# Will this change to a Trainium2 kernel pass its check?

The kernel runs 3 model parts in a row (whispe, codegen350, persimmon) on the 8 cores of one Trainium2 chip. It is written with Tile and Bass and kept as a source tree under src/, which a build step joins into one file. The check builds it, runs it in the instruction-level simulator with the race detector on, and compares the outputs with a reference. The source before the change passes.

## The change

~~~diff
--- a/src/codegen350/ffn.py
+++ b/src/codegen350/ffn.py
@@ -5,13 +5,12 @@
 from src.common.stream import landed
 NUMBER = {(0, 0): 12, (1, 0): 14, (1, 1): 16, (0, 1): 18}
 GELUS = {0: (14, 20), 1: (16, 18)}
-def up(K, b, pair):
-    mem = K.mem
+def up(K, b, pair, tiles=(0, 1)):
     if (b, pair) == (0, 0):
         for j in range(4):
             K.pe.wait_ge(*landed(K, load(f"wu{j}")))
-    for e in range(2):
-        ffn.up(K, NUMBER[b, pair] + e, 2 * pair + e, mem.wu2, CHUNKS, lambda c: quadnorm.gathered(K, b, c))
+    for e in tiles:
+        ffn.up(K, NUMBER[b, pair] + e, 2 * pair + e, K.mem.wu2, CHUNKS, lambda c: quadnorm.gathered(K, b, c))
 def gelu(K, b, pair):
     K.act.wait_ge(K.sem.dn, 12)
     for e in range(2):
@@ -43,6 +42,8 @@
     S, mem, i = K.sem, K.mem, ROUND[b]
     if (n, T) == (0, 0):
         K.pe.wait_ge(S.mg, i + 1)
+    if (i, n, T) == (3, 1, 0):
+        K.pe.wait_ge(S.ex, 24)
     hidden, mixed_rows = terms(K, b)
     ffn.down(K, i, n, T, mixed_rows if n == 0 else hidden + mixed_rows, start=n > 0)
     sent = [((S.sent_p0, 64), (S.sent_p1, 32))[b]] if n == 0 else []
@@ -50,7 +51,4 @@
 def deal(K, b, n):
     S, mem, i, half = K.sem, K.mem, ROUND[b], slice(512 * n, 512 * n + 512)
     ffn.deal(K, i, n, mem.pe[:, b, :, half], mem.part[:, b, :, half], S.r_p[i][n], (S.sent_p0, S.sent_p1)[b])
-def wait_pieces(K):
-    K.pe.wait_ge(K.sem.ea, 8)
-    K.pe.wait_ge(K.sem.ev, 8)
 
--- a/src/common/attention.py
+++ b/src/common/attention.py
@@ -12,13 +12,12 @@
         return min(2 * b + 2, self.keys // 128) if self.causal else self.keys // 128
     def first(self, b, k):
         return max(0, 128 * k - 256 * b) if self.causal else 0
-def score_half(K, A, r, b, T, banks=None):
+def score_half(K, A, r, b, T, banks=None, after=None):
     S, m, banks = K.sem, K.mem, banks or A.score_banks
     q0 = 256 * b + 128 * T
     top = q0 + 128 if A.causal else A.keys
     out = [m.bank(banks[h], 2 if A.keys > 512 else 1) for h in range(2)]
-    if banks == A.score_banks:
-        K.pe.wait_ge(S.mx, 4 * r + 2 * T)
+    K.pe.wait_ge(S.mx, 4 * r + 2 * T if after is None else after)
     spans = [(k, min(top, k + 512)) for k in range(0, top, 512)]
     for k0, k1 in spans:
         for h in range(2):
@@ -30,14 +29,16 @@
         for h in range(2):
             K.pe.matmul(out[h][:, q0:top], lhsT=m.ident[:], rhs=m.mask_qk[:], start=False, stop=True).then_inc(S.sc, 1)
     K.dve.wait_ge(S.sc, 4 * r + 2 * T + 2)
-    n = banks[1] - banks[0]
-    both = m.bank(banks[0], 2 * n).rearrange("q (h k) -> q h k", h=2)[:, :, 0:top]
+    width = 1024 if A.keys > 512 else 512
+    step = (banks[1] - banks[0]) * 512 // width
+    first = banks[0] * 512 // width
+    both = m.psum[:].rearrange("q (x k) -> q x k", k=width)[:, first : first + step + 1 : step, 0:top]
     K.dve.tensor_reduce(out=m.mcol[:, r % 2, T::2], in_=both, axis=AX.X, op=ALU.max, negate=True).then_inc(S.mx, 2)
 def maxima_row(K, A, r, b, bank=None):
     S, m, n = K.sem, K.mem, A.piece0[r]
-    out = m.bank(bank or 4 + n % 2).bitcast(BF)[64:65, 0:512]
+    out = m.bank(4 + n % 2 if bank is None else bank).bitcast(BF)[64:65, 0:512]
     K.pe.wait_ge(S.mx, 4 * r + 4)
-    if n >= 2 and not bank:
+    if n >= 2 and bank is None:
         K.pe.wait_ge(S.ex, n - 1)
     for i in range(4):
         ins = K.pe.transpose(out[:, 128 * i : 128 * i + 128], m.mcol[:, r % 2, i : i + 1], m.ident[:])
--- a/src/common/quadnorm.py
+++ b/src/common/quadnorm.py
@@ -2,7 +2,7 @@
 from src.common.kit import ALU, BF, EPS
 DV0 = 12
 def chain_bank(K, q):
-    return K.mem.bank(7 if q < 3 else 6)
+    return K.mem.bank(7 if q in (0, 2) else 6)
 def read(K, q, src):
     S, st, mv = K.sem, K.mem.stat[:, q, :], K.mem.mv[:, q, :]
     K.dve.bn_stats(out=st, in_=src).then_inc(S.dv, 1)
--- a/src/persimmon/loads.py
+++ b/src/persimmon/loads.py
@@ -1,7 +1,7 @@
 from src.common.exchange import HERE
 from src.common.kit import row
 FREE = 10
-BEHIND = (("r_mix0", 2), ("r_mix1", 2), ("r_h0", 2), ("r_h1", 2), ("r_h2", 2), ("r_p01", 2), ("r_h3", 2), ("r_h4", 8))
+BEHIND = (("r_mix0", 3), ("r_mix1", 3), ("r_h4", 16))
 def loads(K):
     S, m, w = K.sem, K.mem, lambda n: K.ins["persimmon_" + n]
     wu = w("w_up").rearrange("(f j p u) n -> p (f j) u n", f=2, j=4, u=2)
--- a/src/schedule.py
+++ b/src/schedule.py
@@ -58,7 +58,7 @@
     attention.score_half(K, A, 0, 0, 0)
     K.pe.wait_ge(K.sem.qe, 9)
     consts.warm(K, 8, 4)
-    attention.score_half(K, A, 0, 0, 1, banks=(4, 6))
+    attention.score_half(K, A, 0, 0, 1, banks=(4, 6), after=0)
     attention.maxima_row(K, A, 0, 0)
     attention.score_half(K, A, 1, 1, 0)
     vectors.later_vectors(K)
@@ -85,39 +85,39 @@
                 if b == 0:
                     K.pe.wait_ge(K.sem.colv, 2)
                 attention.maxima_row(K, A, b + 1, b + 1, bank=7)
-            if b == 2 and k == 0:
-                quadnorm.combine(K, 0)
-                oproj.finish(K, 0)
-            if b == 2 and k == 3:
-                quadnorm.turn(K, 0, 0)
-            if b and k == 4:
-                oproj.turn(K, b - 1)
-            if b and k == 5:
-                oproj.project(K, b - 1)
+            if (b, k) == (2, 2):
+                oproj.turn(K, 0)
+            if (b, k) == (2, 3):
+                oproj.project(K, 0)
         attention.values(K, A, b, b, 4)
         attention.values(K, A, b, b, 5)
         if b == 0:
             exchange.wait_hello(K)
         oproj.deal_mix(K, b)
+def whispe_ffn(K):
+    quadnorm.combine(K, 0)
+    oproj.finish(K, 0)
+    oproj.turn(K, 1)
+    quadnorm.turn(K, 0, 0)
+    oproj.project(K, 1)
     quadnorm.combine(K, 1)
-    consts.warm(K, 16, 0)
-def whispe_ffn(K):
+    oproj.finish(K, 1)
+    consts.warm(K, 12, 0)
     for m in range(4):
         ffn1.up(K, 0, m)
         if m == 1:
-            oproj.finish(K, 1)
+            quadnorm.turn(K, 1, 1)
+            oproj.turn(K, 2)
         if m == 2:
-            quadnorm.turn(K, 1, 1)
-    oproj.turn(K, 2)
+            oproj.project(K, 2)
     ffn1.down_first(K, 0)
-    oproj.project(K, 2)
+    quadnorm.combine(K, 2)
+    oproj.finish(K, 2)
     pieces1(K, 0)
     deal1(K, 0)
-    quadnorm.combine(K, 2)
-    oproj.finish(K, 2)
     for m in range(4):
         ffn1.up(K, 1, m)
-        if m == 1:
+        if m == 0:
             quadnorm.turn(K, 2, 2)
     ffn1.down_first(K, 1)
     pieces1(K, 1)
@@ -144,52 +144,66 @@
         ffn1.deal(K, b, n)
 def codegen(K):
     A = second.HEADS
-    heads2(K, 0)
+    qkv2.project(K, 0)
+    qkv2.take(K, 0)
     quadnorm.turn(K, 4, 1)
+    qkv2.rotate(K, 0)
+    qkv2.turn_values(K, 0)
+    ffn2.up(K, 0, 0)
+    ffn2.gelu(K, 0, 0)
+    K.pool.wait_ge(*quadnorm.arrived(K, 4))
     deal1(K, 2)
+    heads2(K, 1)
     out1.send(K, 0)
     out1.send(K, 1)
-    ffn2.up(K, 0, 0)
-    ffn2.gelu(K, 0, 0)
-    heads2(K, 1)
     for pair in range(2):
         ffn2.up(K, 1, pair)
         ffn2.gelu(K, 1, pair)
     K.act.preload_act_table_set("exp_and_others")
     qkv2.wait_heads(K)
     attention.score_half(K, A, 3, 1, 0)
-    ffn2.up(K, 0, 1)
+    ffn2.up(K, 0, 1, tiles=(0,))
     attention.score_half(K, A, 3, 1, 1)
+    ffn2.up(K, 0, 1, tiles=(1,))
+    attention.maxima_row(K, A, 3, 1)
     out1.add(K, 2)
-    attention.maxima_row(K, A, 3, 1)
-    for k in range(4):
-        attention.piece(K, A, 3, 1, k)
-        if k:
-            attention.values(K, A, 3, 1, k - 1)
+    attention.piece(K, A, 3, 1, 0)
+    attention.piece(K, A, 3, 1, 1)
+    K.pe.wait_ge(K.sem.ge, 18)
+    K.pe.wait_ge(K.sem.yq, 3)
+    attention.score_half(K, A, 4, 0, 0, banks=(0, 6))
+    attention.piece(K, A, 3, 1, 2)
+    attention.values(K, A, 3, 1, 0)
+    attention.piece(K, A, 3, 1, 3)
+    attention.values(K, A, 3, 1, 1)
+    attention.score_half(K, A, 4, 0, 1, banks=(0, 6))
+    attention.values(K, A, 3, 1, 2)
     attention.values(K, A, 3, 1, 3)
     ffn2.mixed(K, 1)
+    attention.maxima_row(K, A, 4, 0, bank=0)
     ffn2.down_first(K, 1)
+    attention.piece(K, A, 4, 0, 0)
+    attention.piece(K, A, 4, 0, 1)
     ffn2.turn_mix(K, 1)
     pieces2(K, 1)
     out1.send(K, 2)
-    ffn2.wait_pieces(K)
-    attention.score_half(K, A, 4, 0, 0)
-    attention.score_half(K, A, 4, 0, 1)
-    attention.maxima_row(K, A, 4, 0)
-    out2.add(K, 1)
-    norm3.read(K)
-    attention.piece(K, A, 4, 0, 0)
-    attention.piece(K, A, 4, 0, 1)
-    quadnorm.combine(K, 5)
-    norm3.finish(K)
     attention.values(K, A, 4, 0, 0)
     attention.values(K, A, 4, 0, 1)
     ffn2.mixed(K, 0)
-    quadnorm.turn(K, 5, 2)
-    ffn2.turn_mix(K, 0)
     ffn2.gelu(K, 0, 1)
     ffn2.down_first(K, 0)
-    pieces2(K, 0)
+    ffn2.turn_mix(K, 0)
+    out2.add(K, 1)
+    norm3.read(K)
+    for T in range(2):
+        ffn2.down(K, 0, 0, T)
+    quadnorm.combine(K, 5)
+    norm3.finish(K)
+    ffn2.down(K, 0, 1, 0)
+    quadnorm.turn(K, 5, 2)
+    ffn2.down(K, 0, 1, 1)
+    for n in range(2):
+        ffn2.deal(K, 0, n)
     out2.send(K, 1)
 def heads2(K, b):
     qkv2.project(K, b)
--- a/src/whispe/oproj.py
+++ b/src/whispe/oproj.py
@@ -11,11 +11,13 @@
     deal_tokens(K, m.mixg[:, b], m.mix[:, b], S.r_mix[b])
 def turn(K, b):
     S, m = K.sem, K.mem
-    out = m.bank(7).bitcast(BF)[:, 640:896]
-    if b:
-        K.pe.wait_ge(S.hs, b)
+    out = quadnorm.chain_bank(K, b).bitcast(BF)[:, 640:896]
+    if b == 0:
+        K.pe.wait_ge(S.mq, 3)
+    elif b == 1:
+        K.pe.wait_ge(S.mix, 3)
     else:
-        K.pe.wait_ge(S.mq, 3)
+        K.pe.wait_ge(S.hs, 1)
     K.pe.wait_ge(S.r_mix[b], HERE)
     for s in range(8):
         ins = K.pe.transpose(out[:, 32 * s : 32 * s + 32], m.mixg[:, b, s, :], m.ident[0:32, 0:32])
@@ -23,7 +25,7 @@
     K.dve.wait_ge(S.mt, b + 1)
     K.dve.tensor_copy(out=m.mixgT[:, b % 2], in_=out.rearrange("p (s t) -> p s t", s=8)).then_inc(S.mg, 1)
 def project(K, b):
-    S, m, out = K.sem, K.mem, K.mem.bank(7)[:, 0:256]
+    S, m, out = K.sem, K.mem, quadnorm.chain_bank(K, b)[:, 0:256]
     if b == 0:
         for j in range(4):
             K.dve.wait_ge(*landed(K, load(f"xq{j}")))
~~~

## Review

The diff moves the turns, projections and chain banks of the whispe output projection and reorders src/schedule.py. In which order does the old schedule around those hunks issue the work that the change moves?

~~~text
$ cat -n src/schedule.py | sed -n '45,124p'
45	    for i in (4, 5):
46	        norm_in.normalize(K, i)
47	        norm_in.turn(K, i)
48	    qkv.project(K, 1)
49	    norm_in.gain(K, 2)
50	    keep(K, 1)
51	    qkv.project(K, 2)
52	    keep(K, 2)
53	    exchange.hello(K)
54	    tables.widen(K)
55	    K.pe.wait_ge(K.sem.hev, 20)
56	    K.pe.wait_ge(K.sem.hevv, 4)
57	    K.pe.wait_ge(K.sem.qe, 8)
58	    attention.score_half(K, A, 0, 0, 0)
59	    K.pe.wait_ge(K.sem.qe, 9)
60	    consts.warm(K, 8, 4)
61	    attention.score_half(K, A, 0, 0, 1, banks=(4, 6))
62	    attention.maxima_row(K, A, 0, 0)
63	    attention.score_half(K, A, 1, 1, 0)
64	    vectors.later_vectors(K)
65	    tables.turn(K)
66	    K.pe.wait_ge(K.sem.aug, 12)
67	def stats(K, b):
68	    for i in (2 * b, 2 * b + 1):
69	        norm_in.stats(K, i)
70	def keep(K, b):
71	    for x in range(3):
72	        qkv.keep(K, b, x)
73	def whispe_rounds(K):
74	    A = first.HEADS
75	    ahead = {(0, 1): (1, 1), (0, 4): (2, 0), (1, 1): (2, 1)}
76	    for b in range(3):
77	        for k in range(6):
78	            attention.piece(K, A, b, b, k)
79	            if k >= 2:
80	                attention.values(K, A, b, b, k - 2)
81	            if (b, k) in ahead:
82	                r, T = ahead[b, k]
83	                attention.score_half(K, A, r, r, T)
84	            if (b, k) in ((0, 5), (1, 3)):
85	                if b == 0:
86	                    K.pe.wait_ge(K.sem.colv, 2)
87	                attention.maxima_row(K, A, b + 1, b + 1, bank=7)
88	            if b == 2 and k == 0:
89	                quadnorm.combine(K, 0)
90	                oproj.finish(K, 0)
91	            if b == 2 and k == 3:
92	                quadnorm.turn(K, 0, 0)
93	            if b and k == 4:
94	                oproj.turn(K, b - 1)
95	            if b and k == 5:
96	                oproj.project(K, b - 1)
97	        attention.values(K, A, b, b, 4)
98	        attention.values(K, A, b, b, 5)
99	        if b == 0:
100	            exchange.wait_hello(K)
101	        oproj.deal_mix(K, b)
102	    quadnorm.combine(K, 1)
103	    consts.warm(K, 16, 0)
104	def whispe_ffn(K):
105	    for m in range(4):
106	        ffn1.up(K, 0, m)
107	        if m == 1:
108	            oproj.finish(K, 1)
109	        if m == 2:
110	            quadnorm.turn(K, 1, 1)
111	    oproj.turn(K, 2)
112	    ffn1.down_first(K, 0)
113	    oproj.project(K, 2)
114	    pieces1(K, 0)
115	    deal1(K, 0)
116	    quadnorm.combine(K, 2)
117	    oproj.finish(K, 2)
118	    for m in range(4):
119	        ffn1.up(K, 1, m)
120	        if m == 1:
121	            quadnorm.turn(K, 2, 2)
122	    ffn1.down_first(K, 1)
123	    pieces1(K, 1)
124	    deal1(K, 1)
~~~

The old order is printed: turn and project of group b-1 stood at piece 4 and 5 of groups 1 and 2, with combine(0) at line 89; the diff regroups them. From the oproj hunks: which banks and waits do turn, project and finish use?

~~~text
$ cat -n src/whispe/oproj.py | sed -n '1,60p'
1	from src.common import quadnorm
2	from src.common.attention import mix
3	from src.common.exchange import HERE, deal_tokens
4	from src.common.kit import ALU, BF, quarter, rows_of
5	from src.common.stream import landed
6	from src.whispe.config import HEADS, load
7	def deal_mix(K, b):
8	    S, m = K.sem, K.mem
9	    mix(K, HEADS, b, b)
10	    K.pool.wait_ge(S.mix, b + 1)
11	    deal_tokens(K, m.mixg[:, b], m.mix[:, b], S.r_mix[b])
12	def turn(K, b):
13	    S, m = K.sem, K.mem
14	    out = m.bank(7).bitcast(BF)[:, 640:896]
15	    if b:
16	        K.pe.wait_ge(S.hs, b)
17	    else:
18	        K.pe.wait_ge(S.mq, 3)
19	    K.pe.wait_ge(S.r_mix[b], HERE)
20	    for s in range(8):
21	        ins = K.pe.transpose(out[:, 32 * s : 32 * s + 32], m.mixg[:, b, s, :], m.ident[0:32, 0:32])
22	    ins.then_inc(S.mt, 1)
23	    K.dve.wait_ge(S.mt, b + 1)
24	    K.dve.tensor_copy(out=m.mixgT[:, b % 2], in_=out.rearrange("p (s t) -> p s t", s=8)).then_inc(S.mg, 1)
25	def project(K, b):
26	    S, m, out = K.sem, K.mem, K.mem.bank(7)[:, 0:256]
27	    if b == 0:
28	        for j in range(4):
29	            K.dve.wait_ge(*landed(K, load(f"xq{j}")))
30	    K.pe.wait_ge(S.mg, b + 1)
31	    for j in range(4):
32	        K.pe.matmul(out[rows_of(j)], lhsT=m.ones[0:1, 0:32], rhs=m.bo1[0:1, quarter(j)], start=True, stop=False)
33	    for s in range(8):
34	        if b == 0 and s % 2 == 0:
35	            K.pe.wait_ge(*landed(K, load(f"wo{s // 2}")))
36	        for j in range(4):
37	            ins = K.pe.matmul(out[rows_of(j)], lhsT=m.mixgT[:, b % 2, s, :], rhs=m.wo1[:, s, quarter(j)], start=False, stop=s == 7)
38	    ins.then_inc(S.zp, 1)
39	    K.dve.wait_ge(S.zp, b + 1)
40	    K.dve.tensor_tensor(out=m.z[:, b, :], in0=out, in1=m.xq[:, b, :], op=ALU.add).then_inc(S.zc, 1)
41	    K.dve.wait_ge(S.zc, b + 1)
42	    quadnorm.read(K, b, m.z[:, b, :])
43	def finish(K, b):
44	    m = K.mem
45	    if b == 0:
46	        K.dve.wait_ge(K.sem.tq4, 2)
47	    quadnorm.finish(K, b, m.z[:, b, :], m.tableq[:, 0, :], m.tableq[:, 1, :])
~~~

The schedule lines gave the order of the calls but not the contents of quadnorm, whose chain_bank the diff changes for group 1. Which writers and readers use chain_bank, and which semaphores order combine, turn and finish?

~~~text
$ cat -n src/common/quadnorm.py | sed -n '1,80p'
1	from src.common.exchange import HERE, gather
2	from src.common.kit import ALU, BF, EPS
3	DV0 = 12
4	def chain_bank(K, q):
5	    return K.mem.bank(7 if q < 3 else 6)
6	def read(K, q, src):
7	    S, st, mv = K.sem, K.mem.stat[:, q, :], K.mem.mv[:, q, :]
8	    K.dve.bn_stats(out=st, in_=src).then_inc(S.dv, 1)
9	    K.dve.wait_ge(S.dv, DV0 + 4 * q + 1)
10	    K.dve.bn_aggr(out=mv, in_=st).then_inc(S.dv, 1)
11	    K.dve.wait_ge(S.dv, DV0 + 4 * q + 2)
12	    K.dve.scalar_tensor_tensor(out=mv[:, 1:2], in0=mv[:, 0:1], scalar=mv[:, 0:1], in1=mv[:, 1:2], op0=ALU.mult, op1=ALU.add).then_inc(S.cmb, 1)
13	def combine(K, q):
14	    S, m = K.sem, K.mem
15	    K.pe.wait_ge(S.cmb, q + 1)
16	    K.pe.matmul(chain_bank(K, q)[:, 256:258], lhsT=m.quad[:].rearrange("k j t -> k (j t)"), rhs=m.mv[:, q, :], start=True, stop=True).then_inc(S.cmo, 1)
17	def finish(K, q, src, gain=None, bias=None):
18	    S, m = K.sem, K.mem
19	    mom = chain_bank(K, q)[:, 256:258]
20	    cent, out, var, rstd = m.cent[:, q % 2, :], m.hq[:, q % 2, :], m.var[:, q : q + 1], m.rstd[:, q : q + 1]
21	    K.dve.wait_ge(S.cmo, q + 1)
22	    K.dve.tensor_scalar(out=var, in0=mom[:, 0:1], scalar1=mom[:, 0:1], scalar2=mom[:, 1:2], op0=ALU.mult, op1=ALU.subtract).then_inc(S.dv, 1)
23	    K.dve.wait_ge(S.dv, DV0 + 4 * q + 3)
24	    K.dve.tensor_scalar(out=var, in0=var, scalar1=-1.0, scalar2=EPS, op0=ALU.mult, op1=ALU.add).then_inc(S.vr, 1)
25	    K.pool.wait_ge(S.vr, q + 1)
26	    K.pool.tensor_tensor(out=rstd, in0=var, in1=m.half[:], op=ALU.pow).then_inc(S.pw, 1)
27	    if gain is not None:
28	        K.dve.scalar_tensor_tensor(out=cent, in0=src, scalar=mom[:, 0:1], in1=gain, op0=ALU.subtract, op1=ALU.mult).then_inc(S.dv, 1)
29	        K.dve.wait_ge(S.dv, DV0 + 4 * q + 4)
30	    K.dve.wait_ge(S.pw, q + 1)
31	    if q >= 2:
32	        K.dve.wait_ge(S.tq, q - 1)
33	    if gain is not None:
34	        K.dve.scalar_tensor_tensor(out=out, in0=cent, scalar=rstd, in1=bias, op0=ALU.mult, op1=ALU.add).then_inc(S.hq, 1)
35	    else:
36	        K.dve.tensor_scalar(out=out, in0=src, scalar1=mom[:, 0:1], scalar2=rstd, op0=ALU.subtract, op1=ALU.mult).then_inc(S.hq, 1)
37	def turn(K, q, slot):
38	    S, m = K.sem, K.mem
39	    out = chain_bank(K, q).bitcast(BF)[:, 640:896]
40	    K.pe.wait_ge(S.hq, q + 1)
41	    for u in range(2):
42	        t = K.pe.transpose(out[:, 128 * u : 128 * u + 128], m.hq[:, q % 2, u:256:2], m.ident[:])
43	    t.then_inc(S.tq, 1)
44	    K.act.wait_ge(S.tq, q + 1)
45	    K.act.copy(out=m.hT[:, q, :], in_=out).then_inc(S.hs, 1)
46	    K.pool.wait_ge(S.hs, q + 1)
47	    gather(K, m.every[:, slot], m.hT[:, q, :], S.r_h[q])
48	def gathered(K, slot, c):
49	    j, u = divmod(c, 2)
50	    at = 32 * (4 * u + j)
51	    return K.mem.every[:, slot, :, at : at + 32]
52	def arrived(K, q):
53	    return K.sem.r_h[q], HERE
~~~

Banks: oproj turn and chain turn share bfloat16 columns 640:896, project 0:256, moments 256:258; group 1 now moves all of these to bank 6. Hazards: bank 6 still held by attention or ffn, bank 0 and 6 score halves, BEHIND loads. Which banks and waits does attention use?

~~~text
$ cat -n src/common/attention.py | sed -n '1,80p'
1	from dataclasses import dataclass
2	from src.common.kit import ACT, ALU, AX, BF, block, heads
3	SCALE = 0.125
4	@dataclass(frozen=True)
5	class Attention:
6	    keys: int
7	    causal: bool
8	    piece0: dict
9	    score_banks: tuple
10	    mix_bank: int
11	    def chunks(self, b):
12	        return min(2 * b + 2, self.keys // 128) if self.causal else self.keys // 128
13	    def first(self, b, k):
14	        return max(0, 128 * k - 256 * b) if self.causal else 0
15	def score_half(K, A, r, b, T, banks=None):
16	    S, m, banks = K.sem, K.mem, banks or A.score_banks
17	    q0 = 256 * b + 128 * T
18	    top = q0 + 128 if A.causal else A.keys
19	    out = [m.bank(banks[h], 2 if A.keys > 512 else 1) for h in range(2)]
20	    if banks == A.score_banks:
21	        K.pe.wait_ge(S.mx, 4 * r + 2 * T)
22	    spans = [(k, min(top, k + 512)) for k in range(0, top, 512)]
23	    for k0, k1 in spans:
24	        for h in range(2):
25	            last = not A.causal and k1 == top
26	            ins = K.pe.matmul(out[h][:, k0:k1], lhsT=m.qn[heads(h), q0 : q0 + 128], rhs=m.kn[heads(h), k0:k1], start=True, stop=not A.causal or k1 < top)
27	            if last:
28	                ins.then_inc(S.sc, 1)
29	    if A.causal:
30	        for h in range(2):
31	            K.pe.matmul(out[h][:, q0:top], lhsT=m.ident[:], rhs=m.mask_qk[:], start=False, stop=True).then_inc(S.sc, 1)
32	    K.dve.wait_ge(S.sc, 4 * r + 2 * T + 2)
33	    n = banks[1] - banks[0]
34	    both = m.bank(banks[0], 2 * n).rearrange("q (h k) -> q h k", h=2)[:, :, 0:top]
35	    K.dve.tensor_reduce(out=m.mcol[:, r % 2, T::2], in_=both, axis=AX.X, op=ALU.max, negate=True).then_inc(S.mx, 2)
36	def maxima_row(K, A, r, b, bank=None):
37	    S, m, n = K.sem, K.mem, A.piece0[r]
38	    out = m.bank(bank or 4 + n % 2).bitcast(BF)[64:65, 0:512]
39	    K.pe.wait_ge(S.mx, 4 * r + 4)
40	    if n >= 2 and not bank:
41	        K.pe.wait_ge(S.ex, n - 1)
42	    for i in range(4):
43	        ins = K.pe.transpose(out[:, 128 * i : 128 * i + 128], m.mcol[:, r % 2, i : i + 1], m.ident[:])
44	    ins.then_inc(S.mr, 1)
45	    K.act.wait_ge(S.mr, r + 1)
46	    K.act.copy(out=m.qa[64:65, :, block(b)], in_=out.rearrange("o (h q) -> o h q", h=2)).then_inc(S.mq, 1)
47	def piece(K, A, r, b, k):
48	    S, m, n, f = K.sem, K.mem, A.piece0[r] + k, A.first(b, k)
49	    bank = m.bank(4 + n % 2)
50	    if k == 0:
51	        K.pe.wait_ge(S.mq, r + 1)
52	    if n >= 2:
53	        K.pe.wait_ge(S.ex, n - 1)
54	    diagonal = A.causal and 128 * k >= 256 * b
55	    K.pe.matmul(bank[:, 0:256], lhsT=m.ident[:], rhs=m.qn[:, 0:256], start=True, stop=True)
56	    for h in range(2):
57	        at = 256 * h + f
58	        ins = K.pe.matmul(bank[:, at : 256 * h + 256], lhsT=m.ka[:, h, 128 * k : 128 * k + 128], rhs=m.qa[:, h, 256 * b + f : 256 * b + 256], start=True, stop=not diagonal)
59	        if diagonal:
60	            ins = K.pe.matmul(bank[:, at : at + 128], lhsT=m.ident[:], rhs=m.mask_kq[:], start=False, stop=True)
61	    ins.then_inc(S.s2, 1)
62	    K.act.wait_ge(S.s2, n + 1)
63	    if n >= 4:
64	        K.act.wait_ge(S.av, n - 3)
65	    both = bank.rearrange("k (h q) -> k h q", h=2)
66	    K.act.activation(out=m.pT[:, n % 4, :, f:256], in_=both[:, :, f:256], func=ACT.Exp, scale=SCALE).then_inc(S.ex, 1)
67	def values(K, A, r, b, k):
68	    S, m, n = K.sem, K.mem, A.piece0[r] + k
69	    bank = m.bank(A.mix_bank)
70	    K.pe.wait_ge(S.ex, n + 1)
71	    if k == 0 and r:
72	        K.pe.wait_ge(S.mix, r)
73	        if r == 4:
74	            K.pe.wait_ge(S.mg, 4)
75	    for T in range(2):
76	        if A.causal and 128 * k >= 256 * b + 128 * (T + 1):
77	            continue
78	        for h in range(2):
79	            ins = K.pe.matmul(
80	                bank[:, 65 * (2 * T + h) : 65 * (2 * T + h) + 65], lhsT=m.pT[:, n % 4, h, 128 * T : 128 * T + 128], rhs=m.v[:, k, h, :],
~~~

The chain and oproj lines showed counts mg, hs, hq, tq ordering their own columns. The codegen hunks interleave ffn, attention and out2 more deeply. What do the rest of the codegen schedule and its helpers issue, and in which order?

~~~text
$ cat -n src/schedule.py | sed -n '125,204p'
125	    out1.add(K, 0)
126	    norm2.read(K, 0)
127	    for m in range(4):
128	        ffn1.up(K, 2, m)
129	        if m == 1:
130	            quadnorm.combine(K, 3)
131	            norm2.finish(K, 0)
132	    ffn1.down_first(K, 2)
133	    quadnorm.turn(K, 3, 0)
134	    out1.add(K, 1)
135	    norm2.read(K, 1)
136	    pieces1(K, 2)
137	    quadnorm.combine(K, 4)
138	    norm2.finish(K, 1)
139	def pieces1(K, b):
140	    for n, T in ffn1.PIECES:
141	        ffn1.down(K, b, n, T)
142	def deal1(K, b):
143	    for n in range(2):
144	        ffn1.deal(K, b, n)
145	def codegen(K):
146	    A = second.HEADS
147	    heads2(K, 0)
148	    quadnorm.turn(K, 4, 1)
149	    deal1(K, 2)
150	    out1.send(K, 0)
151	    out1.send(K, 1)
152	    ffn2.up(K, 0, 0)
153	    ffn2.gelu(K, 0, 0)
154	    heads2(K, 1)
155	    for pair in range(2):
156	        ffn2.up(K, 1, pair)
157	        ffn2.gelu(K, 1, pair)
158	    K.act.preload_act_table_set("exp_and_others")
159	    qkv2.wait_heads(K)
160	    attention.score_half(K, A, 3, 1, 0)
161	    ffn2.up(K, 0, 1)
162	    attention.score_half(K, A, 3, 1, 1)
163	    out1.add(K, 2)
164	    attention.maxima_row(K, A, 3, 1)
165	    for k in range(4):
166	        attention.piece(K, A, 3, 1, k)
167	        if k:
168	            attention.values(K, A, 3, 1, k - 1)
169	    attention.values(K, A, 3, 1, 3)
170	    ffn2.mixed(K, 1)
171	    ffn2.down_first(K, 1)
172	    ffn2.turn_mix(K, 1)
173	    pieces2(K, 1)
174	    out1.send(K, 2)
175	    ffn2.wait_pieces(K)
176	    attention.score_half(K, A, 4, 0, 0)
177	    attention.score_half(K, A, 4, 0, 1)
178	    attention.maxima_row(K, A, 4, 0)
179	    out2.add(K, 1)
180	    norm3.read(K)
181	    attention.piece(K, A, 4, 0, 0)
182	    attention.piece(K, A, 4, 0, 1)
183	    quadnorm.combine(K, 5)
184	    norm3.finish(K)
185	    attention.values(K, A, 4, 0, 0)
186	    attention.values(K, A, 4, 0, 1)
187	    ffn2.mixed(K, 0)
188	    quadnorm.turn(K, 5, 2)
189	    ffn2.turn_mix(K, 0)
190	    ffn2.gelu(K, 0, 1)
191	    ffn2.down_first(K, 0)
192	    pieces2(K, 0)
193	    out2.send(K, 1)
194	def heads2(K, b):
195	    qkv2.project(K, b)
196	    qkv2.take(K, b)
197	    qkv2.rotate(K, b)
198	    qkv2.turn_values(K, b)
199	def pieces2(K, b):
200	    for n in range(2):
201	        for T in range(2):
202	            ffn2.down(K, b, n, T)
203	        ffn2.deal(K, b, n)
204	def persimmon(K):
~~~

The schedule and bank lines do not show who else uses each PSUM bank. Which lines of src place tiles by bank, by score_banks or through psum directly, and which lines use the semaphores ea, ev, ex, yq and ge?

~~~text
$ grep -rnE 'bank\(|_banks|\.psum|S\.(ea|ev|ex|yq|ge)\b|sem\.(ea|ev|ex|yq|ge)\b' src
src/schedule.py:249:    done = {(S.got0, 1): [K.y0[:, :]], (S.got1, 1): [K.y1[:, :]], **{(S.got2[n], 1): [K.y2[n][:, :]] for n in range(4)}, (S.fin, 2): [*(t[:] for t in m.placed), m.psum[:]]}
src/common/arena.py:55:        self.psum = stack.enter_context(nc.psum_tensor("banks", [128, 8 * 512], F32))
src/common/arena.py:63:    def bank(self, i, n=1):
src/common/arena.py:64:        return self.psum[:, 512 * i : 512 * (i + n)]
src/common/consts.py:54:    out = K.mem.bank(7).bitcast(BF)
src/common/consts.py:61:        K.pe.matmul(K.mem.bank(bank)[:, 0:128], lhsT=K.mem.ident[:], rhs=K.mem.ident[:], start=True, stop=True)
src/common/vectors.py:5:        K.pe.matmul(m.bank(a)[:, 0:256], lhsT=m.spread[rows_of(a)][0:4], rhs=m.vecq[rows_of(a)][0:4], start=True, stop=True).then_inc(S.tp4, 1)
src/common/vectors.py:8:        K.act.copy(out=m.tableq[:, a : a + 2, :], in_=m.bank(a, 2).rearrange("p (a c) -> p a c", a=2)[:, :, 0:256]).then_inc(S.tq4, 1)
src/common/vectors.py:11:    out = m.bank(7).bitcast(BF)
src/common/fold.py:4:    S, m, out = K.sem, K.mem, K.mem.bank(6)[:, 0:256]
src/common/fold.py:6:        K.pe.wait_ge(S.yq, f)
src/common/fold.py:19:    K.dve.tensor_tensor(out=m.y[:, f, :], in0=m.bank(6)[:, 0:256], in1=residual, op=ALU.add).then_inc(S.yq, 1)
src/common/fold.py:21:    K.pool.wait_ge(K.sem.yq, f + 1)
src/common/quadnorm.py:4:def chain_bank(K, q):
src/common/quadnorm.py:5:    return K.mem.bank(7 if q < 3 else 6)
src/common/quadnorm.py:16:    K.pe.matmul(chain_bank(K, q)[:, 256:258], lhsT=m.quad[:].rearrange("k j t -> k (j t)"), rhs=m.mv[:, q, :], start=True, stop=True).then_inc(S.cmo, 1)
src/common/quadnorm.py:19:    mom = chain_bank(K, q)[:, 256:258]
src/common/quadnorm.py:39:    out = chain_bank(K, q).bitcast(BF)[:, 640:896]
src/common/attention.py:9:    score_banks: tuple
src/common/attention.py:16:    S, m, banks = K.sem, K.mem, banks or A.score_banks
src/common/attention.py:19:    out = [m.bank(banks[h], 2 if A.keys > 512 else 1) for h in range(2)]
src/common/attention.py:20:    if banks == A.score_banks:
src/common/attention.py:34:    both = m.bank(banks[0], 2 * n).rearrange("q (h k) -> q h k", h=2)[:, :, 0:top]
src/common/attention.py:38:    out = m.bank(bank or 4 + n % 2).bitcast(BF)[64:65, 0:512]
src/common/attention.py:41:        K.pe.wait_ge(S.ex, n - 1)
src/common/attention.py:49:    bank = m.bank(4 + n % 2)
src/common/attention.py:53:        K.pe.wait_ge(S.ex, n - 1)
src/common/attention.py:66:    K.act.activation(out=m.pT[:, n % 4, :, f:256], in_=both[:, :, f:256], func=ACT.Exp, scale=SCALE).then_inc(S.ex, 1)
src/common/attention.py:69:    bank = m.bank(A.mix_bank)
src/common/attention.py:70:    K.pe.wait_ge(S.ex, n + 1)
src/common/attention.py:86:    rows = m.bank(A.mix_bank)[:, 0:260].rearrange("q (g c) -> q g c", g=4)
src/common/ffn.py:4:    return K.mem.bank(t % 4 // 2)[:, 256 * (t % 2) : 256 * (t % 2) + 256]
src/common/ffn.py:8:        K.pe.wait_ge(S.ge, t - 2)
src/common/ffn.py:14:    K.act.activation(out=halves_first(hid), in_=slot_of(K, t), func=ACT.Gelu_apprx_tanh, bias=bias).then_inc(K.sem.ge, 1)
src/common/ffn.py:19:        K.pe.wait_ge((S.ea, S.ev)[T], e - 1)
src/common/ffn.py:22:            K.mem.bank(2 + d % 4), lhsT=l[:, 128 * T : 128 * T + 128], rhs=r[:, 512 * n : 512 * n + 512],
src/common/ffn.py:33:    (K.act.copy if T == 0 else K.dve.tensor_copy)(out=dst, in_=K.mem.bank(2 + d % 4)).then_inc((S.ea, S.ev)[T], 1)
src/common/ffn.py:36:    K.pool.wait_ge(S.ea, e + 1)
src/common/ffn.py:37:    K.pool.wait_ge(S.ev, e + 1)
src/whispe/config.py:4:HEADS = Attention(keys=768, causal=False, piece0={0: 0, 1: 6, 2: 12}, score_banks=(0, 2), mix_bank=6)
(69 lines in all)
~~~

The grep showed ffn up in banks 0 and 1, ffn down in bank 2 + d % 4, fold in bank 6. Hazards: pieces of round 4 in banks 4 and 5 against the down tiles, now without wait_pieces. How do common ffn counts order these?

~~~text
$ cat -n src/common/ffn.py | sed -n '1,50p'
1	from src.common.exchange import deal_rows
2	from src.common.kit import ACT, halves_first
3	def slot_of(K, t):
4	    return K.mem.bank(t % 4 // 2)[:, 256 * (t % 2) : 256 * (t % 2) + 256]
5	def up(K, t, m, weight, chunks, rhs):
6	    S = K.sem
7	    if t >= 4 and t % 2 == 0:
8	        K.pe.wait_ge(S.ge, t - 2)
9	    for c in range(chunks):
10	        ins = K.pe.matmul(slot_of(K, t), lhsT=weight[:, c, 128 * m : 128 * m + 128], rhs=rhs(c), start=c == 0, stop=c == chunks - 1)
11	    ins.then_inc(S.up, 1)
12	def gelu(K, t, bias, hid):
13	    K.act.wait_ge(K.sem.up, t + 2 - t % 2)
14	    K.act.activation(out=halves_first(hid), in_=slot_of(K, t), func=ACT.Gelu_apprx_tanh, bias=bias).then_inc(K.sem.ge, 1)
15	def down(K, i, n, T, terms, start=True, stop=True):
16	    S, d = K.sem, 4 * i + 2 * n + T
17	    e = d // 2
18	    if e >= 2 and start:
19	        K.pe.wait_ge((S.ea, S.ev)[T], e - 1)
20	    for k, (l, r) in enumerate(terms):
21	        ins = K.pe.matmul(
22	            K.mem.bank(2 + d % 4), lhsT=l[:, 128 * T : 128 * T + 128], rhs=r[:, 512 * n : 512 * n + 512],
23	            start=start and k == 0, stop=stop and k == len(terms) - 1,
24	        )
25	    if stop:
26	        ins.then_inc(S.dn, 1)
27	def keep(K, i, n, T, dst, sent=()):
28	    S, d = K.sem, 4 * i + 2 * n + T
29	    eng = (K.act, K.dve)[T]
30	    for gate in sent:
31	        eng.wait_ge(*gate)
32	    eng.wait_ge(S.dn, d + 1)
33	    (K.act.copy if T == 0 else K.dve.tensor_copy)(out=dst, in_=K.mem.bank(2 + d % 4)).then_inc((S.ea, S.ev)[T], 1)
34	def deal(K, i, n, dst, src, arrival, sent):
35	    S, e = K.sem, 2 * i + n
36	    K.pool.wait_ge(S.ea, e + 1)
37	    K.pool.wait_ge(S.ev, e + 1)
38	    deal_rows(K, dst, src, arrival, sent)
~~~

The down lines close banks 4 and 5 once n is fixed: d = 4*3 + 2 + T gives banks 4 and 5 for n = 1, guarded by the added ex 24. Open: BEHIND now ties the loads to other counts, and some may start earlier. What does the loads file do with those counts, and into which memory?

~~~text
$ cat -n src/persimmon/loads.py | sed -n '1,50p'
1	from src.common.exchange import HERE
2	from src.common.kit import row
3	FREE = 10
4	BEHIND = (("r_mix0", 2), ("r_mix1", 2), ("r_h0", 2), ("r_h1", 2), ("r_h2", 2), ("r_p01", 2), ("r_h3", 2), ("r_h4", 8))
5	def loads(K):
6	    S, m, w = K.sem, K.mem, lambda n: K.ins["persimmon_" + n]
7	    wu = w("w_up").rearrange("(f j p u) n -> p (f j) u n", f=2, j=4, u=2)
8	    wd = w("w_down").rearrange("(k p) n -> p k n", p=128)
9	    out = [
10	        *[(m.wu3[:, c], wu[:, c // 2, c % 2]) for c in range(16)],
11	        *[
12	            (m.wd3[:, k, cols], wd[:, k, cols], (S.q, 9) if k < 6 else (S.zp, 3))
13	            for k in range(8) for cols in (slice(0, 1024), slice(1024, 2048))
14	        ],
15	        (m.bd3[:], row(w("b_down")), (S.up, 12)),
16	    ]
17	    at = FREE
18	    for name, count in BEHIND:
19	        out[at] = (*out[at], (getattr(S, name), HERE))
20	        at += count
21	    return out
~~~

The loads file showed wu3 at indices 0 to 15, ungated except by BEHIND; now 13 waits for r_mix1 and 16 for r_h4. Who turns this list into queue order, and where is wu3 placed?

~~~text
$ grep -rnE 'loads\(|wu3|wd3|def landed|HERE =|mixg\b|mixgT|score_banks=|"(wu3|wd3|wu2|every|mixg|xq|pT)"|def (stream|queue|issue|wait_heads|turn_mix|mixed)|ROUND\b' src
src/schedule.py:228:def landed_rows(K, eng, folds, got):
src/schedule.py:242:    stream.stream(K, 0, loads1.first_loads(K))
src/schedule.py:243:    stream.stream(K, first.load("wo0"), loads1.loads(K))
src/schedule.py:244:    stream.stream(K, second.load("wq"), loads2.loads(K))
src/schedule.py:245:    stream.stream(K, third.load("wu0"), loads3.loads(K))
src/common/arena.py:17:A3, END_A3 = lay(BASE, ("wd3", [128, 8, 2048], BF))
src/common/arena.py:27:    ("wo2", [128, 1024], BF), ("wu2", [128, 8, 512], BF), ("wd2", [128, 4, 1024], BF),
src/common/arena.py:29:D, END_D = lay(END_C, ("wu3", [128, 16, 1024], BF))
src/common/arena.py:41:    ("mcol", [128, 2, 4], BF), ("pT", [128, 4, 2, 256], BF), ("rsum", [128, 4], F32),
src/common/arena.py:42:    ("mix", [128, 5, 2, 128], BF), ("mixT", [128, 2, 256], BF), ("mixg", [32, 3, 8, 128], BF), ("mixgT", [128, 2, 8, 32], BF), ("xq", [128, 3, 256], BF), ("z", [128, 3, 256], F32),
src/common/arena.py:45:    ("every", [128, 3, 8, 256], BF), ("hid", [128, 2, 4, 256], BF), ("part", [128, 2, 2, 1024], BF), ("pe", [128, 3, 2, 1024], BF),
src/common/arena.py:50:assert A3["wd3"][2] + 6 * 4096 <= A["wq1"][2]
src/common/stream.py:2:def stream(K, first, loads, depth=RING):
src/common/stream.py:12:def landed(K, k):
src/whispe/config.py:4:HEADS = Attention(keys=768, causal=False, piece0={0: 0, 1: 6, 2: 12}, score_banks=(0, 2), mix_bank=6)
src/whispe/loads.py:4:def first_loads(K):
src/whispe/loads.py:9:def loads(K):
src/whispe/oproj.py:11:    deal_tokens(K, m.mixg[:, b], m.mix[:, b], S.r_mix[b])
src/whispe/oproj.py:21:        ins = K.pe.transpose(out[:, 32 * s : 32 * s + 32], m.mixg[:, b, s, :], m.ident[0:32, 0:32])
src/whispe/oproj.py:24:    K.dve.tensor_copy(out=m.mixgT[:, b % 2], in_=out.rearrange("p (s t) -> p s t", s=8)).then_inc(S.mg, 1)
src/whispe/oproj.py:37:            ins = K.pe.matmul(out[rows_of(j)], lhsT=m.mixgT[:, b % 2, s, :], rhs=m.wo1[:, s, quarter(j)], start=False, stop=s == 7)
src/persimmon/ffn.py:15:    ffn.up(K, TILE0 + m, m, K.mem.wu3, CHUNKS, rhs)
src/persimmon/ffn.py:36:    return [(hid(K)[:, k, :], K.mem.wd3[:, k, :]) for k in range(8)]
src/persimmon/loads.py:5:def loads(K):
src/persimmon/loads.py:10:        *[(m.wu3[:, c], wu[:, c // 2, c % 2]) for c in range(16)],
src/persimmon/loads.py:12:            (m.wd3[:, k, cols], wd[:, k, cols], (S.q, 9) if k < 6 else (S.zp, 3))
src/persimmon/out.py:30:def landed_on(K, eng, n):
src/codegen350/config.py:5:ROUND = {1: 3, 0: 4}
src/codegen350/config.py:6:HEADS = Attention(keys=512, causal=True, piece0={3: 18, 4: 22}, score_banks=(2, 3), mix_bank=7)
src/codegen350/config.py:7:LOADS = "wq wk wv wo wu0 wu1 wu2 wu3 wd0 wd1 wd2 wd3".split()
src/codegen350/ffn.py:1:from src.codegen350.config import CHUNKS, HEADS, ROUND, load
src/codegen350/ffn.py:20:def turn_mix(K, b):
src/codegen350/ffn.py:21:    S, m, r = K.sem, K.mem, ROUND[b]
src/codegen350/ffn.py:29:def mixed(K, b):
src/codegen350/ffn.py:30:    mix(K, HEADS, ROUND[b], b)
src/codegen350/ffn.py:34:    i, hidden = ROUND[b], terms(K, b)[0]
src/codegen350/ffn.py:36:        for name in ("wo", "wd0", "wd1", "wd2", "wd3"):
src/codegen350/ffn.py:43:    S, mem, i = K.sem, K.mem, ROUND[b]
src/codegen350/ffn.py:51:    S, mem, i, half = K.sem, K.mem, ROUND[b], slice(512 * n, 512 * n + 512)
src/codegen350/loads.py:2:def loads(K):
(44 lines in all)
~~~

The grep placed wu3 at arena line 29, behind region C, wd3 with its own gates q and zp, and mix bank 7 with score banks 2 and 3. The stream itself was not opened. How do turn_mix, down_first and down guard the reordered round 4 tail?

~~~text
$ cat -n src/codegen350/ffn.py | sed -n '1,58p'
1	from src.codegen350.config import CHUNKS, HEADS, ROUND, load
2	from src.common import ffn, quadnorm
3	from src.common.attention import mix
4	from src.common.kit import BF, halves_first
5	from src.common.stream import landed
6	NUMBER = {(0, 0): 12, (1, 0): 14, (1, 1): 16, (0, 1): 18}
7	GELUS = {0: (14, 20), 1: (16, 18)}
8	def up(K, b, pair):
9	    mem = K.mem
10	    if (b, pair) == (0, 0):
11	        for j in range(4):
12	            K.pe.wait_ge(*landed(K, load(f"wu{j}")))
13	    for e in range(2):
14	        ffn.up(K, NUMBER[b, pair] + e, 2 * pair + e, mem.wu2, CHUNKS, lambda c: quadnorm.gathered(K, b, c))
15	def gelu(K, b, pair):
16	    K.act.wait_ge(K.sem.dn, 12)
17	    for e in range(2):
18	        m = 2 * pair + e
19	        ffn.gelu(K, NUMBER[b, pair] + e, K.mem.colb[:, 2 + e, 2 + pair : 3 + pair], K.mem.hid[:, b, m, :])
20	def turn_mix(K, b):
21	    S, m, r = K.sem, K.mem, ROUND[b]
22	    out = m.bank(HEADS.mix_bank).bitcast(BF)[:, 640:896]
23	    K.pe.wait_ge(S.mix, r + 1)
24	    for T in range(2):
25	        ins = K.pe.transpose(out[:, 128 * T : 128 * T + 128], m.mix[:, r, T, :], m.ident[:])
26	    ins.then_inc(S.mt, 1)
27	    K.act.wait_ge(S.mt, r + 1)
28	    K.act.copy(out=halves_first(m.mixT[:, b, :]), in_=out.rearrange("q (s T p) -> q s T p", s=8, T=2)).then_inc(S.mg, 1)
29	def mixed(K, b):
30	    mix(K, HEADS, ROUND[b], b)
31	def terms(K, b):
32	    return [(K.mem.hid[:, b, k, :], K.mem.wd2[:, k, :]) for k in range(4)], [(K.mem.mixT[:, b, :], K.mem.wo2)]
33	def down_first(K, b):
34	    i, hidden = ROUND[b], terms(K, b)[0]
35	    if i == 3:
36	        for name in ("wo", "wd0", "wd1", "wd2", "wd3"):
37	            K.pe.wait_ge(*landed(K, load(name)))
38	    for pair in range(2):
39	        K.pe.wait_ge(K.sem.ge, GELUS[b][pair])
40	        for T in range(2):
41	            ffn.down(K, i, 0, T, hidden[2 * pair : 2 * pair + 2], start=pair == 0, stop=False)
42	def down(K, b, n, T):
43	    S, mem, i = K.sem, K.mem, ROUND[b]
44	    if (n, T) == (0, 0):
45	        K.pe.wait_ge(S.mg, i + 1)
46	    hidden, mixed_rows = terms(K, b)
47	    ffn.down(K, i, n, T, mixed_rows if n == 0 else hidden + mixed_rows, start=n > 0)
48	    sent = [((S.sent_p0, 64), (S.sent_p1, 32))[b]] if n == 0 else []
49	    ffn.keep(K, i, n, T, mem.part[:, b, T, 512 * n : 512 * n + 512], sent)
50	def deal(K, b, n):
51	    S, mem, i, half = K.sem, K.mem, ROUND[b], slice(512 * n, 512 * n + 512)
52	    ffn.deal(K, i, n, mem.pe[:, b, :, half], mem.part[:, b, :, half], S.r_p[i][n], (S.sent_p0, S.sent_p1)[b])
53	def wait_pieces(K):
54	    K.pe.wait_ge(K.sem.ea, 8)
55	    K.pe.wait_ge(K.sem.ev, 8)
~~~

The ffn file and the schedule do not show which banks the codegen heads use. Which waits and banks do project, take, rotate and turn_values set, since the diff moves turn(4) and the up tiles among them?

~~~text
$ grep -rnE 'def |wait_ge|bank|matmul|transpose|then_inc' src/codegen350/qkv.py
6:def project(K, b):
8:    K.pe.wait_ge(*quadnorm.arrived(K, 3 + b))
10:        K.pe.wait_ge(S.ea, 6)
11:        K.pe.wait_ge(S.ev, 6)
13:        K.pe.wait_ge(S.rq, 2)
14:        K.pe.wait_ge(S.ve, 1)
15:    outs = (m.bank(2)[:, 0:256], m.bank(2)[:, 256:512], m.bank(3)[:, 0:256])
17:        K.pe.wait_ge(*landed(K, load(name)))
19:            ins = K.pe.matmul(out, lhsT=w[:, c, :], rhs=quadnorm.gathered(K, b, c), start=c == 0, stop=c == CHUNKS - 1)
20:        ins.then_inc(S.q, 1)
21:def take(K, b):
24:        K.act.wait_ge(S.sw, 2)
25:        K.act.wait_ge(S.t2, T0 + 2)
26:        K.act.wait_ge(S.vtt, 1)
28:        K.act.wait_ge(S.q, Q0 + 3 * b + 2)
29:        K.act.copy(out=m.turn_q[:, x, :], in_=m.bank(2)[:, 256 * x : 256 * x + 256]).then_inc(S.rq, 1)
30:    K.act.wait_ge(S.q, Q0 + 3 * b + 3)
31:    K.act.copy(out=m.turn_v[:], in_=m.bank(3)[:, 0:256]).then_inc(S.vt, 1)
32:def rotate(K, b):
35:        K.pool.wait_ge(S.colv, 2)
36:        K.dve.wait_ge(S.colv, 2)
38:        K.pe.wait_ge(S.r1, 2)
39:        K.pool.wait_ge(S.aug, AUG0 + 4)
42:        K.pe.wait_ge(S.rq, n + 1)
43:        K.pe.matmul(m.bank(4 + x)[:, 0:256], lhsT=m.swap[:], rhs=m.turn_q[:, x, :], start=True, stop=True).then_inc(S.sw, 1)
44:        K.pool.wait_ge(S.rq, n + 1)
45:        K.pool.tensor_tensor(out=m.turn_2[:, x, :], in0=m.turn_q[:, x, :], in1=m.cos[:, block(b)], op=ALU.mult).then_inc(S.t2, 1)
46:        K.dve.wait_ge(S.sw, n + 1)
47:        K.dve.tensor_tensor(out=m.turn_1[:, x, :], in0=m.bank(4 + x)[:, 0:256], in1=m.sin[:, block(b)], op=ALU.mult).then_inc(S.r1, 1)
48:        K.dve.wait_ge(S.r1, n + 1)
49:        K.dve.wait_ge(S.t2, T0 + n + 1)
50:        K.dve.tensor_tensor(out=(m.qn, m.kn)[x][:, block(b)], in0=m.turn_1[:, x, :], in1=m.turn_2[:, x, :], op=ALU.add).then_inc(S.rr, 1)
51:    K.pool.wait_ge(S.t2, T0 + 2 * b + 2)
53:        K.pool.wait_ge(S.rr, 2 * b + x + 1)
55:            K.pool.tensor_copy(out=dst[0:64, h, block(b)], in_=src[heads(h), block(b)]).then_inc(S.aug, 1)
56:def turn_values(K, b):
58:    out = m.bank(3).bitcast(BF)[:, 512:768]
59:    K.pe.wait_ge(S.vt, b + 1)
61:        K.pe.wait_ge(S.ve, 1)
63:        ins = K.pe.transpose(out[:, 128 * T : 128 * T + 128], m.turn_v[:, 128 * T : 128 * T + 128], m.ident[:])
(47 lines in all)
~~~

Open: wu3 chunks 12, 14 and 15 load earlier under BEHIND. Does the arena lay another live tile over wu3?

~~~text
$ cat -n src/common/arena.py | sed -n '1,66p'
1	from math import prod
2	from concourse import mybir
3	from src.common.kit import BF, F32
4	BASE, TOP = 16512, 229344
5	def lay(at, *rows):
6	    plan = {}
7	    for name, shape, dtype in rows:
8	        plan[name] = (shape, dtype, at)
9	        at += (prod(shape[1:]) * (4 if dtype == F32 else 2) + 31) // 32 * 32
10	    return plan, at
11	A, END_A = lay(
12	    BASE,
13	    ("x", [128, 6, 1024], BF), ("h1", [128, 8, 768], BF),
14	    ("wq1", [128, 8, 128], BF), ("wk1", [128, 8, 128], BF), ("wv1", [128, 8, 128], BF),
15	    ("bv1", [1, 128], BF), ("bo1", [1, 1024], BF),
16	)
17	A3, END_A3 = lay(BASE, ("wd3", [128, 8, 2048], BF))
18	B, END_B = lay(END_A, ("wo1", [128, 8, 1024], BF), ("wu1", [128, 8, 512], BF), ("wd1", [128, 4, 1024], BF))
19	B2, END_B2 = lay(
20	    END_A,
21	    ("turn_q", [128, 2, 256], BF), ("turn_1", [128, 2, 256], F32), ("turn_2", [128, 2, 256], F32), ("turn_v", [128, 256], BF),
22	    ("h3", [128, 16, 256], BF), ("relu3", [128, 4, 256], F32), ("bd3", [1, 2048], BF),
23	)
24	C, END_C = lay(
25	    END_B,
26	    ("wq2", [128, 8, 128], BF), ("wk2", [128, 8, 128], BF), ("wv2", [128, 8, 128], BF),
27	    ("wo2", [128, 1024], BF), ("wu2", [128, 8, 512], BF), ("wd2", [128, 4, 1024], BF),
28	)
29	D, END_D = lay(END_C, ("wu3", [128, 16, 1024], BF))
30	E, END_E = lay(
31	    END_D,
32	    ("ident", [128, 128], BF), ("ones", [128, 128], BF), ("sel", [128, 2, 32], BF),
33	    ("quad", [128, 4, 32], F32), ("mask_qk", [128, 128], BF), ("mask_kq", [128, 128], BF),
34	    ("swap", [128, 128], BF), ("s16", [128, 16], F32), ("s32", [128, 32], F32), ("half", [128, 1], F32),
35	    ("veca", [9, 256], BF), ("vecb", [24, 256], BF), ("cola", [128, 4, 9], F32), ("colb", [128, 4, 24], F32),
36	    ("bd12", [33, 1024], BF),
37	    ("vecq", [128, 256], BF), ("spread", [128, 128], BF), ("tableq", [128, 4, 256], BF),
38	    ("cos", [128, 512], BF), ("sin", [128, 512], BF), ("rcos", [128, 4, 16], BF), ("rsin", [128, 4, 16], BF),
39	    ("stat1", [128, 6, 2, 6], F32), ("mv1", [128, 6, 2], F32), ("rstd1", [128, 6], F32),
40	    ("qn", [128, 768], BF), ("kn", [128, 768], BF), ("qa", [128, 2, 768], BF), ("ka", [128, 2, 768], BF), ("v", [128, 6, 2, 65], BF),
41	    ("mcol", [128, 2, 4], BF), ("pT", [128, 4, 2, 256], BF), ("rsum", [128, 4], F32),
42	    ("mix", [128, 5, 2, 128], BF), ("mixT", [128, 2, 256], BF), ("mixg", [32, 3, 8, 128], BF), ("mixgT", [128, 2, 8, 32], BF), ("xq", [128, 3, 256], BF), ("z", [128, 3, 256], F32),
43	    ("stat", [128, 6, 6], F32), ("mv", [128, 6, 2], F32), ("var", [128, 6], F32), ("rstd", [128, 6], F32),
44	    ("cent", [128, 2, 256], F32), ("hq", [128, 2, 256], BF), ("hT", [128, 6, 256], BF),
45	    ("every", [128, 3, 8, 256], BF), ("hid", [128, 2, 4, 256], BF), ("part", [128, 2, 2, 1024], BF), ("pe", [128, 3, 2, 1024], BF),
46	    ("y", [128, 5, 256], BF), ("y3", [128, 4, 128], BF),
47	)
48	E0, _ = lay(E["pe"][2], ("wide", [128, 2, 4, 128], BF))
49	PRELUDE = ("s16", "s32", "veca")
50	assert A3["wd3"][2] + 6 * 4096 <= A["wq1"][2]
51	assert END_A3 <= END_A and END_B2 <= END_B and END_E <= TOP, (END_A3 - END_A, END_B2 - END_B, END_E - TOP)
52	class Arena:
53	    def __init__(self, nc, stack):
54	        stack.enter_context(nc.sbuf_tensor("arena", [128, TOP - BASE], mybir.dt.uint8))
55	        self.psum = stack.enter_context(nc.psum_tensor("banks", [128, 8 * 512], F32))
56	        self.placed = []
57	        for plan in (A, A3, B, B2, C, D, E, E0):
58	            for name, (shape, dtype, at) in plan.items():
59	                t = nc.alloc_sbuf_tensor_at(name, shape, dtype, offset=at)
60	                setattr(self, name, t)
61	                if name not in PRELUDE:
62	                    self.placed.append(t)
63	    def bank(self, i, n=1):
64	        return self.psum[:, 512 * i : 512 * (i + n)]
~~~

The arena shows wu3 alone between END_C and END_D, so earlier loads of its chunks meet no other placed tile; wd3 keeps its gates q 9 and zp 3. Not opened: stream.py, fold.py, the lines of attention.py after line 80, and exchange.py; these stay open. Does the changed kernel pass the check?

## Verdict

1. The change moves group 1's chain to bank 6, spreads the output projection, starts round 4 scores early in banks 0 and 6, and regroups BEHIND.
2. Bank 6, group 1: turn now waits mix 3, since whispe mixes there. combine and turn keep separate columns. Likely closed; the end of mix was not read.
3. Bank 7, group 2: hs 1 follows the copy of quadnorm.turn(0). project's mg 3 comes from DVE after it waited zc. finish(0) read its moments before hq 1, which turn(0) awaited. mixgT slot 0 is rewritten after DVE waited zp 1.
4. Round 4 scores: ge 18 frees bank 0 (tiles 16, 17; tiles 18, 19 use bank 1). yq 3 frees bank 6. The strided view with width 512 selects 0 and 6. mx 18 and 20 order the halves and the row.
5. Banks 4 and 5: down_first(1) uses 2 and 3. down(3, 1, 0) waits ex 24 = 22 + 2, replacing wait_pieces as guard. pT needs av 19 and 20, issued earlier.
6. Tail: down_first(0) waits ge 20 and ea/ev 7; down(0, 0, 0) waits mg 5, and turn_mix(0) precedes it.
7. Loads: wu3 overlays nothing and wd3 keeps its gates.
8. Deadlock weighs most: gather(4) precedes the new Pool wait on r_h4 on each core, and deal1(2) precedes out1.add(2). stream.py, fold.py and exchange.py were not read. No blocking order was found.

Forecast: passes.

## The check

~~~text
tile_stack_whispe_codegen350_persimmon.py: 32 modules, 1322 lines
Relative error of output 0 in the simulator: 3.332e-03
Relative error of output 1 in the simulator: 4.742e-03
Relative error of output 2 in the simulator: 5.638e-03
1 passed
~~~

## What the pass rests on

The check passed; outputs differ from the reference by 3.332e-03 to 5.638e-03. The ex 24 wait looks doubled, since mg 4 comes from the ACT copy issued after both round 4 exponentials, so the yq 3 wait is the choice. Does the run fail when that wait alone is taken away?

The wait for yq 3 stands before the first round 4 score half, which writes bank 6 columns 0:128. The third fold, out1.add(2), leaves its sum in bank 6 columns 0:256, and DVE reads it at src/common/fold.py:19 and increments yq. The score half's own wait, mx 16, is met by reductions that DVE issued before that read, and the ge and mq counts come from ACT. Without the yq wait nothing read so far orders the DVE read before the PE write, so the race detector should report it.

~~~diff
--- a/src/schedule.py
+++ b/src/schedule.py
@@ -170,7 +170,6 @@
     attention.piece(K, A, 3, 1, 0)
     attention.piece(K, A, 3, 1, 1)
     K.pe.wait_ge(K.sem.ge, 18)
-    K.pe.wait_ge(K.sem.yq, 3)
     attention.score_half(K, A, 4, 0, 0, banks=(0, 6))
     attention.piece(K, A, 3, 1, 2)
     attention.values(K, A, 3, 1, 0)
~~~

Data race: the race detector likely raises a RaceCondition on PSUM bank 6 between the DVE read of the third fold and the PE matmul of score_half for round 4, half 0.

~~~text
tile_stack_whispe_codegen350_persimmon.py: 32 modules, 1321 lines
E   concourse.bass_interp.WorkerRaceCondition: Worker process crashed during simulation: 1 (exit code 1), 2 (exit code 1), 3 (exit code 1), 6 (exit code 1), 7 (exit code 1)
E   Worker 1 raised bass_rust.PsumBankConflict: PSUM bank conflict (core 0): PE WRITE(banks) and the earlier DVE READ(banks) both use PSUM bank 6, partitions 0-31, and nothing orders them: the earlier instruction is DVE instruction #124 and engine PE is only synchronized with DVE instructions through #123. Two engines may not access one 2048-byte PSUM bank within the same 32-partition quadrant at the same time, reads included and whether or not their bytes overlap (here partitions 0-127 on DVE and 0-127 on PE): the bank is one single-ported RAM per partition and the hardware does not arbitrate. On trn2 the NEFF runs to completion and NRT reports TRAINIUM_NC_ERROR_TYPE_PSUM_COLLISION (NRT_EXEC_COMPLETED_WITH_ERR, code 1004), a colliding read can return corrupted data and a colliding Activation or DVE write is mostly dropped; measured for every pairing of a PE write, an Activation read or write and a DVE read or write in one block, clean across quadrants and across banks. Order the two with a semaphore wait, or put them on different banks. (neuron-cc's scheduler fences such pairs, in a
E   Prior Instruction I-1953 : DVE TensorTensor wait:S[fo]>=3 out=[dt.bfloat16@timed_kernel/y_169_set+512:[[1280, 128], [1, 256]]] in=[dt.float32@banks_set+3072:[[4096, 128], [1, 256]], dt.float32@timed_kernel/z_157_set+512:[[768, 128], [1, 256]]] op=AluOpType.add  update:S[yq]++1 layer=timed_kernel
E   Current Instruction I-1972 :  PE Matmult out=[dt.float32@banks_set+3072:[[4096, 128], [1, 128]]] in=[dt.bfloat16@timed_kernel/kn_145_set+49152:[[768, 64], [1, 128]], dt.bfloat16@timed_kernel/qn_144_set+49152:[[768, 64], [1, 128]]] start_tensor_calc=True stop_tensor_calc=False tile_size=(64, 128) tile_position=(64, 0)  layer=timed_kernel
E   Prior READ AP: PhysicalAccessPattern(ap=[[4096, 128], [1, 256]], offset=3072, dtype=dt.float32, dynamic_ap_info=None, memref='banks', memsetref='banks_set', shape_register=None, bass_ap=None)
E   Current WRITE AP: PhysicalAccessPattern(ap=[[4096, 128], [1, 128]], offset=3072, dtype=dt.float32, dynamic_ap_info=None, memref='banks', memsetref='banks_set', shape_register=None, bass_ap=None)
E   Prior Instruction Traceback:
E     File "test_sim_stack_whispe_codegen350_persimmon.py", line 1161, in test_tile_stack_whispe_codegen350_persimmon
E       _rtest()
E     File "test_sim_stack_whispe_codegen350_persimmon.py", line 867, in test_tile_stack_whispe_codegen350_persimmon
E       _ret = tile_stack_whispe_codegen350_persimmon_kernel(tc, ins, outs)
E     File "src/main.py:23, in tile_stack_whispe_codegen350_persimmon_kernel
E       schedule__layers(K)
E     File "src/schedule.py:268, in schedule__layers
E       schedule__codegen(K)
E     File "src/schedule.py:169, in schedule__codegen
E       whispe_out__add(K, 2)
E     File "src/whispe/out.py:6, in whispe_out__add
E       common_fold__output_rows(K, b, K.mem.z[:, b, :])
E     File "src/common/fold.py:19, in common_fold__output_rows
E       K.dve.tensor_tensor(out=m.y[:, f, :], in0=m.bank(6)[:, 0:256], in1=residual, op=common_kit__ALU.add).then_inc(S.yq, 1)
E   Current Instruction Traceback:
E     File "test_sim_stack_whispe_codegen350_persimmon.py", line 1161, in test_tile_stack_whispe_codegen350_persimmon
E       _rtest()
E     File "test_sim_stack_whispe_codegen350_persimmon.py", line 867, in test_tile_stack_whispe_codegen350_persimmon
E       _ret = tile_stack_whispe_codegen350_persimmon_kernel(tc, ins, outs)
E     File "src/main.py:23, in tile_stack_whispe_codegen350_persimmon_kernel
E       schedule__layers(K)
E     File "src/schedule.py:268, in schedule__layers
E       schedule__codegen(K)
E     File "src/schedule.py:173, in schedule__codegen
E       common_attention__score_half(K, A, 4, 0, 0, banks=(0, 6))
E     File "src/common/attention.py:25, in common_attention__score_half
E       ins = K.pe.matmul(out[h][:, k0:k1], lhsT=m.qn[common_kit__heads(h), q0 : q0 + 128], rhs=m.kn[common_kit__heads(h), k0:k1], start=True, stop=not A.causal or k1 < top)
E   (The other workers' errors are in this exception's `raised`, and on stderr.)
1 failed
~~~

## Why

In src/schedule.py the change places the first round 4 score half in banks 0 and 6. DVE reads the sum of fold 2 from bank 6 at src/common/fold.py:19 and increments yq; the added PE wait for yq 3 orders that read before the score matmul. The changed kernel passed. With that wait alone removed, worker 1 raised PsumBankConflict on bank 6 between these two instructions. The runs do not isolate the other moves, such as group 1's chain in bank 6, the ex 24 wait or BEHIND.

To carry away: in these runs the PE score write into bank 6 after DVE's read of fold 2 held with the yq 3 wait and failed without it, while the source before the change, which passes, keeps its round 4 scores in banks 2 and 3.

Read before the verdict: src/schedule.py:45-124, src/whispe/oproj.py:1-60, src/common/quadnorm.py:1-80, src/common/attention.py:1-80, src/schedule.py:125-204, src/common/ffn.py:1-50, src/persimmon/loads.py:1-50, src/codegen350/ffn.py:1-58, src/common/arena.py:1-66.
